# Will this change to a Trainium2 kernel pass its check?

The kernel runs 3 model parts in a row (eva02, sana, gemma270) on the 8 cores of one Trainium2 chip. It is written with Tile and Bass and kept as a source tree under src/, which a build step joins into one file. The check builds it, runs it in the instruction-level simulator with the race detector on, and compares the outputs with a reference. The source before the change passes.

## The change

~~~diff
--- a/src/common/arena.py
+++ b/src/common/arena.py
@@ -7,7 +7,7 @@
     "const": 10624,
     "ring": SLOT_BYTES * SLOTS,
     "early": 34816,
-    "mail": 15616,
+    "mail": 15680,
 }
 REGIONS["work"] = END - BASE - sum(REGIONS.values())
 def region_start(name):
--- a/src/common/exchange.py
+++ b/src/common/exchange.py
@@ -1,5 +1,5 @@
 from concourse.replica_groups import get_cc_xor_peer_info, get_hbm_peer
-from src.common.arena import WIDTH
+from src.common.arena import FP32, WIDTH
 ARMS, CORES = 128, 8
 ENGINES = 8
 def route_to_first(logical):
@@ -32,6 +32,9 @@
         m.nc.gpsimd.remote_dma_broadcast_einops(out, in_, remote_sem=there, local_sem=here, **pattern)
         self.sent[name] = (here, m.nc.gpsimd.remote_dma_broadcast_local_sem_inc, None)
         return (there, 16, None)
+    def hello(self):
+        out = self.box("hello", [128, 8, 2], FP32)
+        return self.spread("hello", out, self.m.const["zero"][:, 0:2], [self.m.const["ones_at"]], repeat="R p c -> S p R c")
     def to_peer(self, name, out, in_, after):
         m, g = self.m, self.m.nc.gpsimd
         there, here = self.semaphores(name)
--- a/src/eva02/attend.py
+++ b/src/eva02/attend.py
@@ -1,4 +1,5 @@
 from concourse import mybir
+from src.common import warm
 from src.eva02 import peaks
 OP = mybir.AluOpType
 ACT = mybir.ActivationFunctionType
@@ -58,10 +59,12 @@
 def run(m, L, cols, after_rows):
     for tile in range(8):
         peaks.find(m, L, 0, tile, 2 * (tile % 3))
+        warm.keep(m, 7, 1)
         if tile == 4:
             peaks.to_row(m, L, 0, 0, 6)
-    peaks.find(m, L, 1, 0, 4, False)
+    peaks.score(m, L, 1, 0, 4)
     peaks.to_row(m, L, 0, 1, 7)
+    peaks.reduce(m, L, 1, 0, 4, False)
     after_rows()
     scores(m, L, 0)
     scores(m, L, 1)
--- a/src/eva02/layer.py
+++ b/src/eva02/layer.py
@@ -15,7 +15,7 @@
         m.dve.mark(m.nc.vector.memset(L.zhT[0 : C.OLD, g, C.HID_KT - 1, :], 0.0))
 def begin(m, L):
     L.rstd_at, L.z_at, L.turned, L.hT_at = {}, {}, {}, {0: [], 1: []}
-    L.raw_at, L.products_at, L.turn_free, L.turns, L.arm_at, L.row_at, L.peak_at, L.mix_at = {}, {}, [None, None], 0, {}, {}, {}, {}
+    L.scored, L.raw_at, L.products_at, L.turn_free, L.turns, L.arm_at, L.row_at, L.peak_at, L.mix_at = {}, {}, {}, [None, None], 0, {}, {}, {}, {}
     L.p_at, L.p_free = [None] * 3, [None] * 3
 def projections(m, L, cols):
     act, dve = m.act, m.dve
--- a/src/eva02/peaks.py
+++ b/src/eva02/peaks.py
@@ -1,20 +1,24 @@
 from concourse import mybir
 OP = mybir.AluOpType
 ROW = (64, 0)
-def find(m, L, h, tile, pair, whole=True):
-    q, k, v = L.arm["q"], L.arm["k"], m.nc.vector
-    done = []
+def score(m, L, h, tile, pair):
+    q, k = L.arm["q"], L.arm["k"]
     for half in range(2):
         m.pe.wait(L.arm_at["q", tile // 4], L.arm_at["k", half])
         m.bank_wait(pair + half)
         rhs = k[:, h, half * 512 : half * 512 + 512]
-        done.append(m.pe.mark(m.nc.tensor.matmul(m.psum.bank(pair + half), q[:, h, tile * 128 : (tile + 1) * 128], rhs, start=True, stop=True)))
+        inst = m.nc.tensor.matmul(m.psum.bank(pair + half), q[:, h, tile * 128 : (tile + 1) * 128], rhs, start=True, stop=True)
+        L.scored[h, tile, half] = m.pe.mark(inst)
+def reduce(m, L, h, tile, pair, whole):
     for half in range(1 if whole else 2):
-        m.dve.wait(done[1] if whole else done[half])
+        m.dve.wait(L.scored[h, tile, 1 if whole else half])
         src = m.psum.banks(pair, 2).rearrange("p a b -> p (a b)") if whole else m.psum.bank(pair + half)
-        mark = m.dve.mark(v.tensor_reduce(L.peak[:, h, tile, half : half + 1], src, mybir.AxisListType.X, OP.max))
+        mark = m.dve.mark(m.nc.vector.tensor_reduce(L.peak[:, h, tile, half : half + 1], src, mybir.AxisListType.X, OP.max))
         m.bank_free(mark, *((pair, pair + 1) if whole else (pair + half,)))
     L.peak_at[h, tile] = mark
+def find(m, L, h, tile, pair, whole=True):
+    score(m, L, h, tile, pair)
+    reduce(m, L, h, tile, pair, whole)
 def to_row(m, L, h, half, bank):
     tiles = range(half * 4, half * 4 + 4)
     four = slice(half * 4, half * 4 + 4)
--- a/src/eva02/project.py
+++ b/src/eva02/project.py
@@ -26,7 +26,7 @@
         L.mo.piece(half, L.x1[:, cols], done)
         warm.keep(m, 7, 4, marks[half], done)
     L.mo.close(C.EPS)
-    warm.keep(m, 7, 4, L.mo.joined)
+    warm.keep(m, 7, 2, L.mo.joined)
 def turn_own(m, L, cols):
     m.act.wait(cols.ready)
     m.dve.wait(cols.ready)
--- a/src/sana/layer.py
+++ b/src/sana/layer.py
@@ -3,16 +3,18 @@
 def run(m, L, cols, rows, meanwhile):
     L.m1.close(C.EPS)
     warm.keep(m, 7, 4)
-    warm.keep(m, 7, 4, L.m1.joined)
+    warm.keep(m, 7, 2, L.m1.joined)
     norm_in.turned(m, L, cols)
     m.dve.mark(m.nc.vector.memset(L.part, 0.0))
     qkv.keys(m, L, rows)
     qkv.values(m, L, rows)
     qkv.state(m, L)
     got = mix.trade(m, L)
-    qkv.queries(m, L, cols)
+    qkv.queries(m, L, cols, meanwhile)
     mix.total(m, L, got)
-    meanwhile()
+    meanwhile(3)
+    warm.keep(m, 7, 4)
+    warm.keep(m, 7, 8, got)
     mix.shares(m, L)
     ffn.clear_old(m, L)
     project.project(m, L, rows)
--- a/src/sana/mix.py
+++ b/src/sana/mix.py
@@ -21,20 +21,17 @@
             rows, at = slice(32 * j, 32 * j + 32), slice(g * C.WITH_SUM, (g + 1) * C.WITH_SUM)
             inst[j] = t.matmul(m.psum.bank(j)[:, at], L.qT[rows, g, :], L.state[rows, at], start=True, stop=True)
     done = [m.pe.mark(i) for i in inst]
-    sums = [m.psum.bank(j, C.STATE).rearrange("p (g e) -> p g e", e=C.WITH_SUM) for j in range(4)]
-    for j in range(4):
-        m.dve.wait(done[j])
-        mark = m.dve.mark(v.tensor_scalar(L.den[:, j, :], sums[j][:, :, C.HEAD], C.MIX_EPS, None, OP.add))
-    m.dve.wait(mark)
+    sums = m.psum.banks(0, 4)[:, :, 0 : C.STATE].rearrange("p j (g e) -> p j g e", e=C.WITH_SUM)
+    m.dve.wait(*done)
+    m.dve.wait(m.dve.mark(v.tensor_scalar(L.den, sums[:, :, :, C.HEAD], C.MIX_EPS, None, OP.add)))
     m.dve.wait(m.dve.mark(v.reciprocal(L.den, L.den)))
-    out = L.mix.rearrange("p (g j e) -> p g j e", j=4, e=C.HEAD)
-    for j in range(4):
-        over = L.den[:, j, :].unsqueeze(2).to_broadcast([128, C.GROUPS, C.HEAD])
-        mark = m.dve.mark(v.tensor_tensor(out[:, :, j, :], sums[j][:, :, 0 : C.HEAD], over, OP.mult))
-        m.bank_free(mark, j)
+    out = L.mix.rearrange("p (g j e) -> p j g e", j=4, e=C.HEAD)
     L.mixT_at = []
-    for bank, lane, ks in ((4, m.act, range(0, 5)), (5, m.dve, range(5, 9))):
-        done = turn.blocks(m, bank, [L.mix[:, k * 128 : (k + 1) * 128] for k in ks], [mark])
-        src = m.psum.half_words(bank, len(ks) * 128).rearrange("p (k t) -> p k t", t=128)
-        L.mixT_at.append(turn.out_plain(m, lane, L.mixT[:, ks[0] : ks[-1] + 1, :], src, bank, done))
+    for bank, lane, a, b in ((4, m.act, 0, 4), (5, m.dve, 4, 9)):
+        over = L.den[:, :, a:b].unsqueeze(3).to_broadcast([128, 4, b - a, C.HEAD])
+        mark = m.dve.mark(v.tensor_tensor(out[:, :, a:b, :], sums[:, :, a:b, 0 : C.HEAD], over, OP.mult))
+        turned = turn.blocks(m, bank, [L.mix[:, k * 128 : (k + 1) * 128] for k in range(a, b)], [mark])
+        src = m.psum.half_words(bank, (b - a) * 128).rearrange("p (k t) -> p k t", t=128)
+        L.mixT_at += [turn.out_plain(m, lane, L.mixT[:, a:b, :], src, bank, turned)] * (b - a)
+    m.bank_free(mark, 0, 1, 2, 3)
 
--- a/src/sana/project.py
+++ b/src/sana/project.py
@@ -8,7 +8,7 @@
     for c in range(C.CHUNKS):
         w = m.stream.use(f"s_o{c}")
         a, b = c * C.CHUNK, (c + 1) * C.CHUNK
-        done = dense.group(m, c, C.CHUNK, lambda k: L.mixT[:, k, :], lambda k: w[:, k, :], range(C.KT), rows.row("sana_b_o", a, b), lambda k: L.mixT_at)
+        done = dense.group(m, c, C.CHUNK, lambda k: L.mixT[:, k, :], lambda k: w[:, k, :], range(C.KT), rows.row("sana_b_o", a, b), lambda k: L.mixT_at[k])
         m.stream.done(f"s_o{c}", done)
         m.dve.wait(done)
         for lo, hi in ((a, min(b, C.Y_WIDTH)), (C.Y_WIDTH, b)):
@@ -19,7 +19,7 @@
         L.m2.piece(c, L.x1[:, a:b], mark)
     warm.keep(m, 7, 4, mark)
     L.m2.close(C.EPS)
-    warm.keep(m, 7, 4, L.m2.joined)
+    warm.keep(m, 7, 2, L.m2.joined)
 def turned(m, L, cols):
     m.act.wait(cols.ready)
     m.dve.wait(cols.ready)
--- a/src/sana/qkv.py
+++ b/src/sana/qkv.py
@@ -34,7 +34,7 @@
     m.dve.wait(m.pe.mark(inst))
     L.part_at = m.dve.mark(m.nc.vector.tensor_copy(L.part[:, 0 : C.STATE], m.psum.bank(6, C.STATE)))
     m.bank_free(L.part_at, 6)
-def queries(m, L, cols):
+def queries(m, L, cols, between):
     L.qT_at = []
     for c in range(C.CHUNKS):
         w = m.stream.use(f"s_q{c}")
@@ -46,4 +46,5 @@
             mark = m.act.mark(m.nc.scalar.activation(L.qT[:, c * 3 + t, :], src, ACT.Relu, bias=cols.col("sana_b_q", c * 3 + t), scale=1.0))
         m.bank_free(mark, c)
         L.qT_at.append(mark)
+        between(c)
 
--- a/src/schedule.py
+++ b/src/schedule.py
@@ -40,6 +40,7 @@
         tokens.load_trig(m, E)
         tokens.load_all(m, E)
         consts.build(m)
+        hello = m.exchange.hello()
         for x in (cols, scols, gcols):
             x.clear()
         cols.load(m.act)
@@ -51,6 +52,7 @@
         attend.run(m, E, cols, rows.clear)
         m.preload("Silu")
         m.stream.issue(upto=m.stream.loads[14].name)
+        m.sp.wait(hello)
         load_cache(m, G, "k", E.early_free)
         tokens.load_own(m, E)
         rows.load(m.sp, ROWS)
@@ -65,10 +67,11 @@
         there = [m.exchange.to_first("y0", y0_all, E.y, E.y_at)]
     with m.section("sana"):
         m.preload("Gelu_apprx_tanh")
-        def while_state_travels():
-            gemma_tables.build(m, G, gcols)
-            for i in range(len(cache.GROUPS)):
-                cache.turn_keys(m, G, i, 3 + i % 4, (m.act, m.dve)[i % 2])
+        def while_state_travels(i):
+            if i == 3:
+                return gemma_tables.build(m, G, gcols)
+            for n in range(3 * i, 3 * i + 3):
+                cache.turn_keys(m, G, n, 4 + n % 3, m.dve)
         sana.run(m, S, scols, rows, while_state_travels)
         m.stream.issue()
         m.exchange.await_at_first(there[0], y0_all)
~~~

## Review

The diff adds hello in src/common/exchange.py, which broadcasts const "zero" after the mark ones_at, and widens the mail region in src/common/arena.py by 64 bytes. This look asks how box and spread place the tile, which semaphores they take, and who waits on the sender's side.

~~~text
$ cat -n src/common/exchange.py | sed -n '1,75p'
1	from concourse.replica_groups import get_cc_xor_peer_info, get_hbm_peer
2	from src.common.arena import WIDTH
3	ARMS, CORES = 128, 8
4	ENGINES = 8
5	def route_to_first(logical):
6	    peer = get_cc_xor_peer_info(logical, logical % CORES)
7	    mask, kept = peer.peer_dma_mask, 0
8	    for bit in range(16):
9	        if mask >> bit & 1 and kept.bit_count() < ENGINES:
10	            kept |= 1 << bit
11	    assert kept.bit_count() == ENGINES
12	    return peer.peer_pid, peer.peer_routing_id, kept
13	class Exchange:
14	    PAIR_ENGINES = 16
15	    def __init__(self, m):
16	        self.m = m
17	        self.at = 0
18	        self.sent = {}
19	    def box(self, name, shape, dtype):
20	        n = WIDTH[dtype]
21	        for d in shape[1:]:
22	            n *= d
23	        t = self.m.sbuf.place(name, shape, dtype, "mail", self.at)
24	        self.at += -(-n // 32) * 32
25	        return t
26	    def semaphores(self, name):
27	        return self.m.tc.alloc_semaphore(f"{name}_there"), self.m.tc.alloc_semaphore(f"{name}_here")
28	    def spread(self, name, out, in_, after, **pattern):
29	        m = self.m
30	        there, here = self.semaphores(name)
31	        m.pool.wait(*after)
32	        m.nc.gpsimd.remote_dma_broadcast_einops(out, in_, remote_sem=there, local_sem=here, **pattern)
33	        self.sent[name] = (here, m.nc.gpsimd.remote_dma_broadcast_local_sem_inc, None)
34	        return (there, 16, None)
35	    def to_peer(self, name, out, in_, after):
36	        m, g = self.m, self.m.nc.gpsimd
37	        there, here = self.semaphores(name)
38	        m.pool.wait(*after)
39	        for arm in g.switch_core_id(n=ARMS):
40	            peer = get_hbm_peer(arm.pa)
41	            assert peer.peer_dma_mask.bit_count() == self.PAIR_ENGINES
42	            g.remote_dma(out, in_, there, here, peer.peer_pid, peer.peer_routing_id, peer.peer_dma_mask)
43	        self.sent[name] = (here, self.PAIR_ENGINES, None)
44	        return (there, self.PAIR_ENGINES, None)
45	    def to_first(self, name, whole, in_, after):
46	        m, g = self.m, self.m.nc.gpsimd
47	        there, here = self.semaphores(name)
48	        m.pool.wait(*after)
49	        for arm in g.switch_core_id(n=ARMS):
50	            rank = arm.logical % CORES
51	            if rank:
52	                g.remote_dma(whole[rank * 128 : (rank + 1) * 128, :], in_, there, here, *route_to_first(arm.logical))
53	            else:
54	                g.sem_inc(here, ENGINES)
55	        self.sent[name] = (here, ENGINES, None)
56	        m.named.append(whole)
57	        return there
58	    def await_at_first(self, there, whole):
59	        m, s = self.m, self.m.nc.sync
60	        total = (CORES - 1) * ENGINES
61	        s.wait_ge(there, (s.partition_id() == 0) * total)
62	        s.clobber_nop([s.lower_ap(whole)])
63	        m.also[m.sp.mark(s.nop())] = [whole]
64	    def settle(self, *arrivals):
65	        self.m.pool.wait(*self.sent.values(), *arrivals)
~~~

Lines 19 to 34 place the box in region mail at a running offset rounded to 32 bytes and give each name its own two semaphores; line 65 waits the senders in settle. The diff's src/schedule.py hunk splits while_state_travels into four steps. This look asks where cache.GROUPS is used.

~~~text
$ cat -n src/schedule.py | sed -n '1,80p'
1	from src.common import consts, order
2	from src.common.arena import Shelf
3	from src.common.exchange import Exchange
4	from src.common.machine import Machine
5	from src.common.stream import Stream
6	from src.eva02 import attend, layer as eva02, project, tokens
7	from src.eva02.plan import Plan as EvaPlan, loads as eva_loads
8	from src.gemma270 import cache, layer as gemma, tables as gemma_tables
9	from src.gemma270.plan import Plan as GemmaPlan, cols as gemma_cols, load_cache, loads as gemma_loads
10	from src.sana import layer as sana, norm_in
11	from src.sana.plan import Plan as SanaPlan, loads as sana_loads
12	EVA_COLS = [("eva02_g_a", 8), ("eva02_b_a", 8), ("eva02_g_m", 8), ("eva02_b_m", 8), ("eva02_g_hid", 11), ("eva02_b_hid", 11), ("eva02_b_q", 1), ("eva02_b_k", 1), ("eva02_b_v", 1)]
13	SANA_COLS = [("sana_g_a", 9), ("sana_b_a", 9), ("sana_g_m", 9), ("sana_b_m", 9), ("sana_b_q", 9), ("sana_b_mup", 12)]
14	ROWS = [("eva02_b_gate", 0, 0), ("sana_b_o", 0, 1344), ("eva02_b_up", 32, 0), ("sana_b_mdown", 32, 1344)]
15	ROWS += [("sana_b_k", 64, 0), ("sana_b_v", 64, 1152), ("eva02_b_o", 96, 0), ("eva02_b_down", 96, 1024)]
16	def store(nc, out, sent, own):
17	    for rows, target in order.halves(own, order.blocks(out[:, :])[0]):
18	        nc.sync.dma_start(out=target, in_=rows)
19	    target = out[:, :].rearrange("(i s r) d -> i s r d", s=8, r=2)
20	    source = sent.rearrange("(s r i) d -> i s r d", s=8, r=2)
21	    nc.sync.dma_start(out=target[:, 1:8], in_=source[:, 1:8], cond=nc.sync.partition_id() == 0)
22	def program(tc, ins, outs):
23	    nc = tc.nc
24	    y0_all = nc.dram_tensor("y0_all", [1024, 1024], outs[0].dtype)[:, :]
25	    y1_all = nc.dram_tensor("y1_all", [1024, 1152], outs[0].dtype)[:, :]
26	    m = Machine(tc, ins)
27	    m.stream, m.exchange = Stream(m), Exchange(m)
28	    m.stream.plan(eva_loads(ins) + sana_loads(ins) + gemma_loads(ins))
29	    E = EvaPlan(m)
30	    S = SanaPlan(m, E.y)
31	    G = GemmaPlan(m, S.y)
32	    shelf = Shelf(m.sbuf, "c", "const")
33	    consts.place(m, shelf)
34	    cols = consts.Columns(m, shelf, "e", EVA_COLS)
35	    scols = consts.Columns(m, shelf, "s", SANA_COLS)
36	    gcols = consts.Columns(m, shelf, "g", gemma_cols())
37	    rows = consts.Rows(m, shelf, 2496)
38	    with m.section("eva02"):
39	        consts.load(m, m.act)
40	        tokens.load_trig(m, E)
41	        tokens.load_all(m, E)
42	        consts.build(m)
43	        for x in (cols, scols, gcols):
44	            x.clear()
45	        cols.load(m.act)
46	        eva02.begin(m, E)
47	        eva02.fill(m, E)
48	        tokens.tables(m, E)
49	        cols.turn(3)
50	        eva02.projections(m, E, cols)
51	        attend.run(m, E, cols, rows.clear)
52	        m.preload("Silu")
53	        m.stream.issue(upto=m.stream.loads[14].name)
54	        load_cache(m, G, "k", E.early_free)
55	        tokens.load_own(m, E)
56	        rows.load(m.sp, ROWS)
57	        scols.load(m.sp)
58	        gcols.load(m.sp)
59	        project.trade(m, E)
60	        scols.turn(3)
61	        gcols.turn(4)
62	        eva02.rest(m, E, cols, rows, lambda half, mark: norm_in.moments(m, S, half, mark))
63	        load_cache(m, G, "v", [E.recv_at])
64	        m.stream.issue(upto="s_up0")
65	        there = [m.exchange.to_first("y0", y0_all, E.y, E.y_at)]
66	    with m.section("sana"):
67	        m.preload("Gelu_apprx_tanh")
68	        def while_state_travels():
69	            gemma_tables.build(m, G, gcols)
70	            for i in range(len(cache.GROUPS)):
71	                cache.turn_keys(m, G, i, 3 + i % 4, (m.act, m.dve)[i % 2])
72	        sana.run(m, S, scols, rows, while_state_travels)
73	        m.stream.issue()
74	        m.exchange.await_at_first(there[0], y0_all)
75	    store(nc, outs[0], y0_all, E.y)
76	    with m.section("gemma270_attention"):
77	        m.preload("Exp")
78	        there.append(m.exchange.to_first("y1", y1_all, S.y, [S.y_at]))
79	        gemma.attention(m, G, S.y_at)
80	        m.exchange.await_at_first(there[1], y1_all)
~~~

Lines 66 to 72 show that the old code built the tables first and then turned len(cache.GROUPS) groups in banks 3 + i % 4, split over two engines; the new steps 0 to 2 take groups 3*i to 3*i+2 in banks 4 + n % 3, and step 3 builds the tables. This look at src/gemma270/cache.py, named by the cache import on line 8, asks how many groups exist and what turn_keys waits on.

~~~text
$ cat -n src/gemma270/cache.py | sed -n '1,60p'
1	from src.common import turn
2	from src.gemma270 import config as C
3	GROUPS = [(b, t, min(t + 4, C.TILES)) for b in range(C.SEQS) for t in range(0, C.TILES, 4)]
4	def turn_keys(m, L, group, bank, lane):
5	    b, t0, t1 = GROUPS[group]
6	    sources = [L.k[:, b, t, f, :] for t in range(t0, t1) for f in range(2)]
7	    done = turn.blocks(m, bank, sources, [L.kv_at["k", b]])
8	    src = m.psum.half_words(bank, len(sources) * 128)
9	    dst = L.k[:, b, t0:t1, :, :].rearrange("p t f e -> p (t f e)")
10	    L.keys_at = getattr(L, "keys_at", []) + [turn.out_plain(m, lane, dst, src, bank, done)]
~~~

Line 3 makes one group per sequence and per four tiles; line 7 hands kv_at["k", b] to turn.blocks as the mark to come after, and line 10 collects one mark per group into keys_at. Hazards so far: groups left unturned or an index past the end. This look asks for the values of SEQS, TILES, CHUNKS and KT, and who reads keys_at.

~~~text
$ grep -rnE '^ *(SEQS|TILES|CHUNKS|CHUNK|KT|GROUPS|STATE|HEAD|HEADS|WITH_SUM|KEYS|CACHE|WIDTH|D|DIM|MAX|LEN|OLD)\b.*=|^[A-Z_]+(, [A-Z_]+)+ = |keys_at|hello|ones_at|"mail"|"zero"|mixT_at|qT_at' src
src/sana/mix.py:15:    m.pe.wait(L.state_at, L.qT_at)
src/sana/mix.py:35:    L.mixT_at = []
src/sana/mix.py:39:        L.mixT_at.append(turn.out_plain(m, lane, L.mixT[:, ks[0] : ks[-1] + 1, :], src, bank, done))
src/sana/config.py:1:D, HID, HEADS, HEAD = 1152, 2880 // 2, 36, 32
src/sana/config.py:2:EPS, MIX_EPS = 1e-5, 1e-6
src/sana/config.py:3:KT = D // 128
src/sana/config.py:4:CHUNK = 384
src/sana/config.py:5:CHUNKS = D // CHUNK
src/sana/config.py:8:OLD = 128 * HID_KT - HID
src/sana/config.py:9:WITH_SUM = HEAD + 1
src/sana/config.py:10:GROUPS = HEADS // 4
src/sana/config.py:11:STATE = GROUPS * WITH_SUM
src/sana/project.py:11:        done = dense.group(m, c, C.CHUNK, lambda k: L.mixT[:, k, :], lambda k: w[:, k, :], range(C.KT), rows.row("sana_b_o", a, b), lambda k: L.mixT_at)
src/sana/qkv.py:16:        mark = m.act.mark(m.nc.scalar.activation(L.k[:, c * C.CHUNK : (c + 1) * C.CHUNK], m.psum.bank(c, C.CHUNK), ACT.Relu, bias=m.const["zero"][:, 0:1]))
src/sana/qkv.py:38:    L.qT_at = []
src/sana/qkv.py:48:        L.qT_at.append(mark)
src/common/norm.py:6:    m.pool.wait(m.dve.mark(m.nc.vector.tensor_scalar(out, var, eps, None, OP.add)), m.const["ones_at"])
src/common/arena.py:3:WIDTH = {FP32: 4, BF16: 2}
src/common/arena.py:4:BASE, END = 16512, 228320
src/common/arena.py:5:SLOT_BYTES, SLOTS = 7168, 15
src/common/arena.py:10:    "mail": 15616,
src/common/consts.py:18:    for name, n, dtype in (("ones", 128, BF16), ("ones32", 128, FP32), ("zero", 8, FP32), ("minus_half", 16, FP32), ("spare", 8, FP32)):
src/common/consts.py:30:    for name, value in (("ones", 1.0), ("ones32", 1.0), ("zero", 0.0), ("minus_half", -0.5)):
src/common/consts.py:31:        c["ones_at"] = m.pool.mark(nc.gpsimd.memset(c[name], value))
src/common/consts.py:32:    m.pool.wait(c["ones_at"])
src/common/exchange.py:3:ARMS, CORES = 128, 8
src/common/exchange.py:23:        t = self.m.sbuf.place(name, shape, dtype, "mail", self.at)
src/gemma270/config.py:1:D, HEADS, HEAD, FFN_OWN = 640, 4, 256, 256
src/gemma270/config.py:3:SEQS, CORES = 2, 8
src/gemma270/config.py:5:KT = D // 128
src/gemma270/config.py:6:TILES = PAST // 128
src/gemma270/rms.py:9:    m.pe.wait(after, m.const["ones_at"])
src/gemma270/ffn.py:31:    done = m.act.mark(m.nc.scalar.activation(flat, m.psum.bank(0, 2 * N), ACT.Gelu_apprx_tanh, bias=m.const["zero"][:, 0:1]))
src/gemma270/cache.py:3:GROUPS = [(b, t, min(t + 4, C.TILES)) for b in range(C.SEQS) for t in range(0, C.TILES, 4)]
src/gemma270/cache.py:10:    L.keys_at = getattr(L, "keys_at", []) + [turn.out_plain(m, lane, dst, src, bank, done)]
src/gemma270/attend.py:8:    m.pe.wait(L.q_at, *L.keys_at)
src/gemma270/attend.py:20:    m.pe.wait(done, m.const["ones_at"])
src/gemma270/attend.py:54:    L.p_at = m.act.mark(m.nc.scalar.activation(L.p.rearrange(flat), L.s.rearrange(flat), ACT.Exp, bias=m.const["zero"][:, 0:1], scale=C.SCORE_SCALE))
src/eva02/config.py:1:D, HIDDEN, HEADS, HEAD = 1024, 2688, 16, 64
src/eva02/config.py:2:TOKENS, CORES, OWN = 1024, 8, 128
(49 lines in all)
~~~

SEQS is 2 and CHUNKS is 1152 // 384 = 3, so steps 0 to 2 call turn_keys for n = 0 to 8, nine groups, while line 3 of cache.py makes an even number. PAST was not printed. This look asks for PAST, and for the lines of src/gemma270 that name kv_at, keys_at, turn_keys or GROUPS.

~~~text
$ grep -rnE 'PAST|kv_at|keys_at|turn_keys|GROUPS|L\.k\b|early|def out_plain' src/gemma270
src/gemma270/config.py:2:PAST = 2176
src/gemma270/config.py:6:TILES = PAST // 128
src/gemma270/plan.py:9:        self.k = s.place("g_k", [128, C.SEQS, C.TILES, 2, 128], BF16, "early", 0)
src/gemma270/plan.py:10:        self.v = s.place("g_v", [128, C.SEQS, C.TILES, 2, 128], BF16, "early", 17408)
src/gemma270/plan.py:63:    L.kv_at = getattr(L, "kv_at", {})
src/gemma270/plan.py:69:            L.kv_at[n, b] = batch.all
src/gemma270/cache.py:3:GROUPS = [(b, t, min(t + 4, C.TILES)) for b in range(C.SEQS) for t in range(0, C.TILES, 4)]
src/gemma270/cache.py:4:def turn_keys(m, L, group, bank, lane):
src/gemma270/cache.py:5:    b, t0, t1 = GROUPS[group]
src/gemma270/cache.py:6:    sources = [L.k[:, b, t, f, :] for t in range(t0, t1) for f in range(2)]
src/gemma270/cache.py:7:    done = turn.blocks(m, bank, sources, [L.kv_at["k", b]])
src/gemma270/cache.py:9:    dst = L.k[:, b, t0:t1, :, :].rearrange("p t f e -> p (t f e)")
src/gemma270/cache.py:10:    L.keys_at = getattr(L, "keys_at", []) + [turn.out_plain(m, lane, dst, src, bank, done)]
src/gemma270/attend.py:8:    m.pe.wait(L.q_at, *L.keys_at)
src/gemma270/attend.py:14:                inst = t.matmul(m.psum.bank(6)[:, at : at + 4], L.k[:, b, tile, f, :], L.q16[:, b, f, :], start=f == 0, stop=f == 1)
src/gemma270/attend.py:57:    m.pe.wait(L.p_at, L.kv_at["v", 0], L.kv_at["v", 1])
src/gemma270/qkv.py:33:    L.qkv_at = m.dve.mark(m.nc.vector.tensor_copy(L.qkv, m.psum.bank(3, 24).rearrange("p (j b) -> p j b", b=2)))
src/gemma270/qkv.py:34:    m.bank_free(L.qkv_at, 3)
src/gemma270/qkv.py:39:    done = rms.square(m, sq, x, L.qkv_at)
~~~

PAST is 2176, so TILES is 2176 // 128 = 17, five groups per sequence and ten in all; n = 0 to 8 leaves group 9, sequence 1 and tile 16, unturned. Line 14 of src/gemma270/attend.py reads L.k by tile. This look asks whether that read covers tile 16.

~~~text
$ cat -n src/gemma270/attend.py | sed -n '1,72p'
1	from concourse import mybir
2	from src.gemma270 import config as C
3	OP = mybir.AluOpType
4	ACT = mybir.ActivationFunctionType
5	T = C.TILES
6	def scores(m, L):
7	    t, v = m.nc.tensor, m.nc.vector
8	    m.pe.wait(L.q_at, *L.keys_at)
9	    m.bank_wait(6)
10	    for b in range(C.SEQS):
11	        for tile in range(T):
12	            at = (b * T + tile) * 4
13	            for f in range(2):
14	                inst = t.matmul(m.psum.bank(6)[:, at : at + 4], L.k[:, b, tile, f, :], L.q16[:, b, f, :], start=f == 0, stop=f == 1)
15	    L.s_at = m.pe.mark(inst)
16	    m.dve.wait(L.q_at)
17	    for b in range(C.SEQS):
18	        k = L.k16[:, :, b : b + 1].to_broadcast([128, 2, 4])
19	        done = m.dve.mark(v.tensor_tensor(L.prod[:, b, :, :], L.q16[:, b, :, :], k, OP.mult))
20	    m.pe.wait(done, m.const["ones_at"])
21	    m.bank_wait(5)
22	    for f in range(2):
23	        inst = t.matmul(m.psum.bank(5, 8).rearrange("p (b h) -> p b h", h=4), m.const["ones32"], L.prod[:, :, f, :], start=f == 0, stop=f == 1)
24	    m.dve.wait(m.pe.mark(inst))
25	    L.new_at = m.dve.mark(v.tensor_copy(L.s[:, :, T, :], m.psum.bank(5, 8).rearrange("p (b h) -> p b h", h=4)))
26	    m.bank_free(L.new_at, 5)
27	def softmax(m, L):
28	    t, v, dve = m.nc.tensor, m.nc.vector, m.dve
29	    past = m.psum.bank(6, 2 * T * 4).rearrange("p (b t h) -> p b t h", t=T, h=4)
30	    dve.wait(L.s_at)
31	    peak = L.peak.rearrange("p (b h) -> p b h", h=4)
32	    done = dve.mark(v.tensor_reduce(peak, past.rearrange("p b t h -> p b h t"), mybir.AxisListType.X, OP.max))
33	    m.pe.wait(done)
34	    m.bank_wait(3)
35	    turned = m.psum.bank(3)[0:8, 0:128]
36	    dve.wait(m.pe.mark(t.transpose(turned, L.peak, m.const["eye32"])))
37	    done = dve.mark(v.tensor_reduce(L.top[0:8, 0:1], turned, mybir.AxisListType.X, OP.max))
38	    m.bank_free(done, 3)
39	    dve.wait(done)
40	    diag = L.diag[0:8, 5, 0:8]
41	    m.pe.wait(dve.mark(v.tensor_scalar(diag, m.const["eye32"][0:8, 0:8], L.top[0:8, 0:1], None, OP.mult)))
42	    m.bank_wait(7)
43	    dve.wait(m.pe.mark(t.matmul(m.psum.bank(7, 8), m.const["ones32"][0:8, :], diag, start=True, stop=True)), L.new_at)
44	    top = L.sums.rearrange("p (b h) -> p b h", h=4)
45	    done = dve.mark(v.tensor_tensor(top, m.psum.bank(7, 8).rearrange("p (b h) -> p b h", h=4), L.s[:, :, T, :], OP.max))
46	    m.bank_free(done, 7)
47	    dve.wait(done)
48	    for b in range(2):
49	        dve.mark(v.tensor_tensor(L.s[:, b, 0:T, :], past[:, b, :, :], top[:, b, :].unsqueeze(1).to_broadcast([128, T, 4]), OP.subtract))
50	    done = dve.mark(v.tensor_tensor(L.s[:, :, T, :], L.s[:, :, T, :], top, OP.subtract))
51	    m.bank_free(done, 6)
52	    m.act.wait(done)
53	    flat = "p b t h -> p (b t h)"
54	    L.p_at = m.act.mark(m.nc.scalar.activation(L.p.rearrange(flat), L.s.rearrange(flat), ACT.Exp, bias=m.const["zero"][:, 0:1], scale=C.SCORE_SCALE))
55	def values(m, L):
56	    t, v, dve = m.nc.tensor, m.nc.vector, m.dve
57	    m.pe.wait(L.p_at, L.kv_at["v", 0], L.kv_at["v", 1])
58	    m.bank_wait(0)
59	    sums = m.psum.bank(0, 8 * T).rearrange("p (b t h) -> p b t h", t=T, h=4)
60	    for b in range(2):
61	        inst = t.matmul(sums[:, b, :, :], m.const["ones"], L.p[:, b, 0:T, :], start=True, stop=True)
62	    summed = m.pe.mark(inst)
63	    m.bank_wait(1)
64	    for b in range(2):
65	        for f in range(2):
66	            at = (b * 2 + f) * 4
67	            for tile in range(T):
68	                inst = t.matmul(m.psum.bank(1)[:, at : at + 4], L.v[:, b, tile, f, :], L.p[:, b, tile, :], start=tile == 0, stop=tile == T - 1)
69	    mixed = m.pe.mark(inst)
70	    dve.wait(summed)
71	    total = L.top.rearrange("p (b h) -> p b h", h=4)
72	    done = dve.mark(v.tensor_reduce(total, sums.rearrange("p b t h -> p b h t"), mybir.AxisListType.X, OP.add))
~~~

Memory is worked out from the source here. Work is END - BASE minus the other regions, 211808 - 10624 - 107520 - 34816 - 15680 = 43168 after the change against 43232 before. This look asks which tiles sit in work and how far the furthest reaches.

~~~text
$ grep -rnE '"work"|\.box\(|Shelf\(|def (place|take|keep|bank_wait|bank_free|banks|blocks|settle)|settle\(|assert ' src
src/sana/plan.py:8:        assert y0.tensor.manual_sbuf_range[0] == region_start("work") + Y0_AT
src/sana/plan.py:9:        w = Shelf(m.sbuf, "s", "work")
src/sana/plan.py:20:        w2 = Shelf(m.sbuf, "s", "work", mark)
src/sana/plan.py:24:        assert w2.at <= Y0_AT, w2.at
src/sana/plan.py:25:        w3 = Shelf(m.sbuf, "s", "work", mark)
src/sana/plan.py:29:        assert w3.at <= Y0_AT, w3.at
src/sana/plan.py:30:        self.hT_peer = m.exchange.box("s_hT_peer", [128, C.KT, 128], BF16)
src/sana/plan.py:31:        self.part_peer = m.exchange.box("s_part_peer", [128, C.D], BF16)
src/sana/plan.py:32:        self.shares = m.exchange.box("s_shares", [128, 8, C.SHARE], FP32)
src/sana/plan.py:33:        self.state = m.exchange.box("s_state", [128, 8 * C.SHARE], BF16)
src/schedule.py:32:    shelf = Shelf(m.sbuf, "c", "const")
src/schedule.py:85:        m.exchange.settle()
src/common/turn.py:4:def blocks(m, bank, sources, after=()):
src/common/warm.py:1:def keep(m, bank, count, *after):
src/common/arena.py:12:REGIONS["work"] = END - BASE - sum(REGIONS.values())
src/common/arena.py:25:        assert nc.sbuf_base == END, nc.sbuf_base
src/common/arena.py:26:    def place(self, name, shape, dtype, region, offset):
src/common/arena.py:30:        assert offset % 32 == 0 and offset + n <= REGIONS[region], f"{name}: {offset}+{n} > {REGIONS[region]}"
src/common/arena.py:54:    def banks(self, b, n):
src/common/order.py:2:def blocks(t):
src/common/machine.py:73:    def bank_wait(self, bank):
src/common/machine.py:75:    def bank_free(self, mark, *banks):
src/common/consts.py:12:def place(m, shelf):
src/common/consts.py:95:        assert i < n
src/common/exchange.py:11:    assert kept.bit_count() == ENGINES
src/common/exchange.py:41:            assert peer.peer_dma_mask.bit_count() == self.PAIR_ENGINES
src/common/exchange.py:64:    def settle(self, *arrivals):
src/gemma270/plan.py:11:        w = Shelf(s, "g", "work", 35840)
src/gemma270/plan.py:43:        self.all = m.exchange.box("g_all", [128, 8, C.KT, 2], FP32)
src/gemma270/plan.py:44:        self.parts = m.exchange.box("g_parts", [128, 8, C.KT * C.TOKENS], FP32)
src/build.py:87:            assert isinstance(n.ctx, ast.Load) and n.lineno == n.end_lineno, f"{at}: not supported"
src/build.py:181:    def place(name):
src/eva02/plan.py:9:        w = Shelf(s, "e", "work")
src/eva02/plan.py:26:        self.mixT = place("e_mixT", [128, C.TOKENS], BF16, "work", 38368)
src/eva02/plan.py:27:        self.own = place("e_own", [128, C.D], BF16, "work", 40416)
src/eva02/plan.py:28:        self.recv = m.exchange.box("e_recv", [128, 8, 128], BF16)
src/eva02/plan.py:29:        f = Shelf(s, "f", "work")
src/eva02/plan.py:32:        self.zT = [f.put("zT", [128, C.KT, 128], BF16), m.exchange.box("f_zT_peer", [128, C.KT, 128], BF16)]
src/eva02/plan.py:43:        self.half_peer = [m.exchange.box(f"f_half_peer{g}", [128, 2], FP32) for g in range(2)]
src/eva02/plan.py:44:        self.part_peer = m.exchange.box("f_part_peer", [128, C.D], BF16)
(41 lines in all)
~~~

e_own ends at 40416 + 2048 = 42464, assuming C.D 1024 in BF16, below 43168; the box rise of 64 equals the rise of mail. The shelf that begins at 35840 in src/gemma270/plan.py has 43168 - 35840 = 7328 bytes left. This look asks whether its tiles fit.

~~~text
$ cat -n src/gemma270/plan.py | sed -n '1,72p'
1	from src.common.arena import BF16, FP32, Shelf
2	from src.common.machine import Batch
3	from src.common.stream import Load
4	from src.gemma270 import config as C
5	class Plan:
6	    def __init__(self, m, y1):
7	        self.y1 = y1
8	        s = m.sbuf
9	        self.k = s.place("g_k", [128, C.SEQS, C.TILES, 2, 128], BF16, "early", 0)
10	        self.v = s.place("g_v", [128, C.SEQS, C.TILES, 2, 128], BF16, "early", 17408)
11	        w = Shelf(s, "g", "work", 35840)
12	        self.one_plus = w.put("one_plus", [128, 20], FP32)
13	        self.gain = w.put("gain", [128, 5, 2], FP32)
14	        self.rot = w.put("rot", [128, 2, 5, 2], FP32)
15	        self.xT = w.put("xT", [128, C.KT, 2], FP32)
16	        self.sq = w.put("sq", [128, 80], FP32)
17	        self.rstd = w.put("rstd", [128, 5], FP32)
18	        self.diag = w.put("diag", [128, 6, 16], FP32)
19	        self.tmp = w.put("tmp", [128, 80], FP32)
20	        self.h = w.put("h", [128, C.KT, 2], BF16)
21	        self.qkv = w.put("qkv", [128, 12, 2], FP32)
22	        self.a = w.put("a", [128, 5, 2, 2], FP32)
23	        self.b = w.put("b", [128, 5, 2, 2], FP32)
24	        self.q16 = w.put("q16", [128, 2, 2, 4], BF16)
25	        self.k16 = w.put("k16", [128, 2, 2], BF16)
26	        self.prod = w.put("prod", [128, 2, 2, 4], FP32)
27	        self.s = w.put("s", [128, 2, C.TILES + 1, 4], FP32)
28	        self.p = w.put("p", [128, 2, C.TILES + 1, 4], BF16)
29	        self.peak = w.put("peak", [128, 8], FP32)
30	        self.top = w.put("top", [128, 8], FP32)
31	        self.sums = w.put("sums", [128, 8], FP32)
32	        self.fresh = w.put("fresh", [128, 2, 2, 4], FP32)
33	        self.mix = w.put("mix", [128, 8, 2], BF16)
34	        self.y = w.put("y", [128, C.KT, 2], FP32)
35	        self.xm = w.put("xm", [128, C.KT, 2], FP32)
36	        self.h2 = w.put("h2", [128, C.KT, C.TOKENS], BF16)
37	        self.gelu = w.put("gelu", [128, 2, C.TOKENS], FP32)
38	        self.hid = w.put("hid", [128, 2, C.TOKENS], BF16)
39	        self.part = w.put("part", [128, C.KT, C.TOKENS], FP32)
40	        self.fin = w.put("fin", [128, C.KT, C.TOKENS], FP32)
41	        self.out16 = w.put("out16", [128, C.KT, C.TOKENS], BF16)
42	        self.rows = w.put("rows", [128, C.D], BF16)
43	        self.all = m.exchange.box("g_all", [128, 8, C.KT, 2], FP32)
44	        self.parts = m.exchange.box("g_parts", [128, 8, C.KT * C.TOKENS], FP32)
45	def cols():
46	    n = lambda x: "gemma270_" + x
47	    return [(n("g_a"), 5), (n("g_a2"), 5), (n("g_m"), 5), (n("g_m2"), 5), (n("g_qn"), 2), (n("g_kn"), 2), (n("cos"), 1), (n("sin"), 1)]
48	def ktiles(w, a, b, rows=None):
49	    lo, hi = rows or (0, w.shape[0])
50	    return w[lo:hi, a:b].rearrange("(k p) n -> p k n", p=128)
51	def loads(ins):
52	    w = {k: ins["gemma270_w_" + k] for k in ("q", "k", "v", "o", "gate", "up", "down")}
53	    return [
54	        Load("g_q0", [(0, [128, 5, 640], ktiles(w["q"], 0, 640))]),
55	        Load("g_q1k", [(0, [128, 5, 384], ktiles(w["q"], 640, 1024)), (1920, [128, 5, 256], ktiles(w["k"], 0, 256))]),
56	        Load("g_vg", [(0, [128, 5, 256], ktiles(w["v"], 0, 256)), (1280, [128, 5, 256], ktiles(w["gate"], 0, 256))]),
57	        Load("g_o0", [(0, [128, 5, 640], ktiles(w["o"], 0, 640, (0, 640)))]),
58	        Load("g_o1d", [(0, [128, 3, 640], ktiles(w["o"], 0, 640, (640, 1024))), (1920, [128, 2, 640], ktiles(w["down"], 0, 640))]),
59	        Load("g_up", [(0, [128, 5, 256], ktiles(w["up"], 0, 256))]),
60	    ]
61	def load_cache(m, L, which, after):
62	    m.sp.wait(*after)
63	    L.kv_at = getattr(L, "kv_at", {})
64	    for n, dst in ((which, getattr(L, which)),):
65	        for b in range(C.SEQS):
66	            batch = Batch(m.tc, f"cache_{n}{b}")
67	            src = m.ins[f"gemma270_{n}_past"][b, 0].rearrange("(t p) (f e) -> p t f e", p=128, f=2)
68	            batch.add(m.sp, dst[:, b, :, :, :].rearrange("p t f e -> p t (f e)"), src.rearrange("p t f e -> p t (f e)"))
69	            L.kv_at[n, b] = batch.all
~~~

The gemma tiles sum to under 7328 bytes at 32-byte rounding if TOKENS is SEQS * CORES = 16; its value is not printed, so this count rests on that assumption. Group 9 therefore stays as the leading risk. The diff also passes got from mix.trade to warm.keep. This look at src/sana/mix.py asks what got is, who waits for it, and what the new mix order leaves guarded.

~~~text
$ cat -n src/sana/mix.py | sed -n '1,41p'
1	from concourse import mybir
2	from src.common import turn
3	from src.sana import config as C
4	OP = mybir.AluOpType
5	def trade(m, L):
6	    return m.exchange.spread("shares", L.shares, L.part, [L.part_at], rearrange="R p (S c) -> S p R c")
7	def total(m, L, got):
8	    m.dve.wait(got)
9	    with m.nc.allow_low_precision("the sum is fp32, the result is a matmul operand"):
10	        inst = m.nc.vector.tensor_reduce(L.total, L.shares.rearrange("p r c -> p c r"), mybir.AxisListType.X, OP.add)
11	    L.state_at = m.exchange.spread("state", L.state, L.total, [m.dve.mark(inst)], repeat="R p c -> S p (R c)")
12	    m.stream.hold("s_down0", L.state_at)
13	def shares(m, L):
14	    v, t = m.nc.vector, m.nc.tensor
15	    m.pe.wait(L.state_at, L.qT_at)
16	    inst = [None] * 4
17	    for j in range(4):
18	        m.bank_wait(j)
19	    for g in range(C.GROUPS):
20	        for j in range(4):
21	            rows, at = slice(32 * j, 32 * j + 32), slice(g * C.WITH_SUM, (g + 1) * C.WITH_SUM)
22	            inst[j] = t.matmul(m.psum.bank(j)[:, at], L.qT[rows, g, :], L.state[rows, at], start=True, stop=True)
23	    done = [m.pe.mark(i) for i in inst]
24	    sums = [m.psum.bank(j, C.STATE).rearrange("p (g e) -> p g e", e=C.WITH_SUM) for j in range(4)]
25	    for j in range(4):
26	        m.dve.wait(done[j])
27	        mark = m.dve.mark(v.tensor_scalar(L.den[:, j, :], sums[j][:, :, C.HEAD], C.MIX_EPS, None, OP.add))
28	    m.dve.wait(mark)
29	    m.dve.wait(m.dve.mark(v.reciprocal(L.den, L.den)))
30	    out = L.mix.rearrange("p (g j e) -> p g j e", j=4, e=C.HEAD)
31	    for j in range(4):
32	        over = L.den[:, j, :].unsqueeze(2).to_broadcast([128, C.GROUPS, C.HEAD])
33	        mark = m.dve.mark(v.tensor_tensor(out[:, :, j, :], sums[j][:, :, 0 : C.HEAD], over, OP.mult))
34	        m.bank_free(mark, j)
35	    L.mixT_at = []
36	    for bank, lane, ks in ((4, m.act, range(0, 5)), (5, m.dve, range(5, 9))):
37	        done = turn.blocks(m, bank, [L.mix[:, k * 128 : (k + 1) * 128] for k in ks], [mark])
38	        src = m.psum.half_words(bank, len(ks) * 128).rearrange("p (k t) -> p k t", t=128)
39	        L.mixT_at.append(turn.out_plain(m, lane, L.mixT[:, ks[0] : ks[-1] + 1, :], src, bank, done))
~~~

The diff adds warm.keep on bank 7 with one matmul per tile inside attend.run and again with got, and lowers other counts. Independently of the mix lines, this look at src/common/machine.py asks how wait, mark, bank_wait and bank_free act, and whether waiting on a list or on a remote arrival is handled.

~~~text
$ cat -n src/common/machine.py | sed -n '1,80p'
1	from contextlib import contextmanager
2	from concourse import mybir
3	from src.common import arena
4	class Lane:
5	    def __init__(self, tc, engine, name):
6	        self.e = engine
7	        self.sem = tc.alloc_semaphore(f"{name}_count")
8	        self.n, self.seen, self.section = 0, {}, None
9	    def enter(self, section):
10	        self.n, self.section = 0, section
11	        self.seen = {k: v for k, v in self.seen.items() if k[1] is None}
12	    def mark(self, inst):
13	        inst.then_inc(self.sem, 1)
14	        self.n += 1
15	        return (self.sem, self.n, self.section)
16	    @property
17	    def so_far(self):
18	        return (self.sem, self.n, self.section)
19	    def wait(self, *marks):
20	        for m in marks:
21	            if isinstance(m, list):
22	                self.wait(*m)
23	            elif m is not None and m[2] in (None, self.section):
24	                sem, value, section = m
25	                key = (id(sem), section)
26	                if self.seen.get(key, 0) < value:
27	                    self.e.wait_ge(sem, value)
28	                    self.seen[key] = value
29	class Batch:
30	    def __init__(self, tc, name):
31	        self.sem = tc.alloc_semaphore(name)
32	        self.n = 0
33	    def add(self, lane, out, in_):
34	        lane.e.dma_start(out=out, in_=in_).then_inc(self.sem, 16)
35	        self.n += 16
36	    @property
37	    def all(self):
38	        return (self.sem, self.n, None)
39	class Machine:
40	    def __init__(self, tc, ins):
41	        nc = tc.nc
42	        self.tc, self.nc, self.ins = tc, nc, ins
43	        self.pe = Lane(tc, nc.tensor, "pe")
44	        self.act = Lane(tc, nc.scalar, "act")
45	        self.dve = Lane(tc, nc.vector, "dve")
46	        self.pool = Lane(tc, nc.gpsimd, "pool")
47	        self.sp = Lane(tc, nc.sync, "sp")
48	        self.lanes = (self.pe, self.act, self.dve, self.pool, self.sp)
49	        self.sbuf = arena.Sbuf(nc)
50	        self.psum = arena.Psum(nc)
51	        self.const = {}
52	        self.stream = None
53	        self.exchange = None
54	    @contextmanager
55	    def section(self, name):
56	        done = {}
57	        for lane in self.lanes:
58	            lane.enter(name)
59	        self.psum.free = [None] * 8
60	        before = {i.name for i in self.nc.all_instructions()}
61	        with self.tc.tile_critical(name=name, done=done):
62	            self.also, self.named = {}, []
63	            yield self
64	            body = [i for i in self.nc.all_instructions() if i.name not in before]
65	            mine = [*self.sbuf.touched(body), self.psum.t[:], *self.named]
66	            for lane in self.lanes[:4]:
67	                if lane.n:
68	                    done[(lane.sem, lane.n)] = mine
69	            for (sem, value, _), tensors in self.also.items():
70	                done[(sem, value)] = tensors
71	    def preload(self, function):
72	        self.nc.scalar.preload_act_table(getattr(mybir.ActivationFunctionType, function))
73	    def bank_wait(self, bank):
74	        self.pe.wait(self.psum.free[bank])
75	    def bank_free(self, mark, *banks):
76	        for b in banks:
77	            self.psum.free[b] = mark
~~~

Got is one (there, 16, None) tuple, which Lane.wait accepts; the new mix takes one DVE order, and bank_free of banks 0 to 3 carries the later mark. Still open are the warm and turn guards on banks 4 to 7. This look asks whether warm.keep, turn.blocks and turn.out_plain call bank_wait and bank_free.

~~~text
$ grep -rnE '^def (keep|blocks|out_plain|group)|bank_wait|bank_free|m\.pe\.wait|lane\.wait|def banks|\.mark\(|matmul|transpose' src/common
src/common/turn.py:4:def blocks(m, bank, sources, after=()):
src/common/turn.py:5:    m.pe.wait(m.const["eye_at"], *after)
src/common/turn.py:6:    m.bank_wait(bank)
src/common/turn.py:10:        inst = m.nc.tensor.transpose(out[0:n, i * 128 : i * 128 + src.shape[0]], src, m.const["eye"][0 : src.shape[0], 0 : src.shape[0]])
src/common/turn.py:11:    return m.pe.mark(inst)
src/common/turn.py:13:    lane.wait(after)
src/common/turn.py:21:        marks.append(lane.mark(inst))
src/common/turn.py:22:    m.bank_free(marks[-1], bank)
src/common/turn.py:24:def out_plain(m, lane, dst, src, bank, after):
src/common/turn.py:25:    lane.wait(after)
src/common/turn.py:27:    mark = lane.mark(inst)
src/common/turn.py:28:    m.bank_free(mark, bank)
src/common/norm.py:6:    m.pool.wait(m.dve.mark(m.nc.vector.tensor_scalar(out, var, eps, None, OP.add)), m.const["ones_at"])
src/common/norm.py:8:    return m.pool.mark(m.nc.gpsimd.tensor_tensor(out, out, half, OP.pow))
src/common/norm.py:17:        self.last = self.m.dve.mark(self.m.nc.vector.bn_stats(self.stats[:, i, :], view))
src/common/norm.py:22:        self.joined = m.dve.mark(v.bn_aggr(self.mv, self.stats.rearrange("p a b -> p (a b)")))
src/common/norm.py:26:        return self.m.dve.mark(self.m.nc.vector.tensor_scalar(out, in_, self.mv[:, 0:1], self.rstd, OP.subtract, OP.mult))
src/common/warm.py:1:def keep(m, bank, count, *after):
src/common/warm.py:2:    m.pe.wait(*after)
src/common/warm.py:3:    m.bank_wait(bank)
src/common/warm.py:5:        inst = m.nc.tensor.matmul(m.psum.bank(bank), m.const["eye"], m.const["spare_row"], start=True, stop=True)
src/common/warm.py:6:    m.bank_free(m.pe.mark(inst), bank)
src/common/arena.py:54:    def banks(self, b, n):
src/common/stream.py:33:        self.m.pe.wait(load.ready)
src/common/stream.py:37:        self.m.pe.wait(load.ready)
src/common/stream.py:50:                lane.wait(self.loads[i - arena.SLOTS].freed)
src/common/stream.py:51:            lane.wait(*load.after)
src/common/order.py:2:def blocks(t):
src/common/machine.py:73:    def bank_wait(self, bank):
src/common/machine.py:75:    def bank_free(self, mark, *banks):
src/common/consts.py:31:        c["ones_at"] = m.pool.mark(nc.gpsimd.memset(c[name], value))
src/common/consts.py:33:    m.pool.mark(nc.gpsimd.tensor_tensor(c["spare"][:, 0:1], c["ones32"][:, 0:1], c["minus_half"][:, 0:1], OP.pow))
src/common/consts.py:35:    m.dve.wait(m.dve.mark(nc.vector.memset(hot, 0.0)))
src/common/consts.py:37:        c["hot_at"] = m.dve.mark(nc.vector.memset(hot[32 * i : 32 * i + 1, i, :], 1.0))
src/common/consts.py:39:    c["eye_at"] = m.dve.mark(nc.vector.tensor_copy(c["pair"], c["raw"]))
src/common/consts.py:46:        self.zeroed = self.m.pool.mark(self.m.nc.gpsimd.memset(self.t, 0.0))
src/common/consts.py:49:        lane.wait(self.zeroed)
src/common/consts.py:58:        self.m.pe.wait(self.loaded, self.m.const["hot_at"])
src/common/consts.py:71:        self.zeroed = self.m.pool.mark(self.m.nc.gpsimd.memset(self.raw, 0.0))
src/common/consts.py:74:        lane.wait(self.zeroed)
(56 lines in all)
~~~

Both warm.keep and turn wait on the bank's last mark and free it afterwards, so banks 4 to 7 stay guarded there. Still open is the eva02 change that puts to_row between score and reduce. This look at src/eva02/peaks.py asks whether to_row waits on marks that reduce sets, or touches banks 4 and 5.

~~~text
$ cat -n src/eva02/peaks.py | sed -n '1,45p'
1	from concourse import mybir
2	OP = mybir.AluOpType
3	ROW = (64, 0)
4	def find(m, L, h, tile, pair, whole=True):
5	    q, k, v = L.arm["q"], L.arm["k"], m.nc.vector
6	    done = []
7	    for half in range(2):
8	        m.pe.wait(L.arm_at["q", tile // 4], L.arm_at["k", half])
9	        m.bank_wait(pair + half)
10	        rhs = k[:, h, half * 512 : half * 512 + 512]
11	        done.append(m.pe.mark(m.nc.tensor.matmul(m.psum.bank(pair + half), q[:, h, tile * 128 : (tile + 1) * 128], rhs, start=True, stop=True)))
12	    for half in range(1 if whole else 2):
13	        m.dve.wait(done[1] if whole else done[half])
14	        src = m.psum.banks(pair, 2).rearrange("p a b -> p (a b)") if whole else m.psum.bank(pair + half)
15	        mark = m.dve.mark(v.tensor_reduce(L.peak[:, h, tile, half : half + 1], src, mybir.AxisListType.X, OP.max))
16	        m.bank_free(mark, *((pair, pair + 1) if whole else (pair + half,)))
17	    L.peak_at[h, tile] = mark
18	def to_row(m, L, h, half, bank):
19	    tiles = range(half * 4, half * 4 + 4)
20	    four = slice(half * 4, half * 4 + 4)
21	    m.dve.wait(L.peak_at[h, tiles[-1]])
22	    first, second = L.peak[:, h, four, 0], L.peak[:, h, four, h]
23	    m.pe.wait(m.dve.mark(m.nc.vector.tensor_tensor(L.peak16[:, h, four], first, second, OP.max)))
24	    m.bank_wait(bank)
25	    row = slice(ROW[h], ROW[h] + 1)
26	    for i, t in enumerate(tiles):
27	        out = m.psum.bank(bank)[row, i * 128 : (i + 1) * 128]
28	        inst = m.nc.tensor.matmul(out, L.peak16[:, h, t : t + 1], m.const["eye"], start=True, stop=True)
29	    m.act.wait(m.pe.mark(inst), L.arm_filled)
30	    mark = m.act.mark(m.nc.scalar.copy(L.arm["q"][row, h, half * 512 : half * 512 + 512], m.psum.bank(bank)[row, :]))
31	    m.bank_free(mark, bank)
32	    L.row_at[h, half] = mark
~~~

to_row for head 0 waits on peak_at[0, 7], set before the head 1 score, and uses bank 7, so banks 4 and 5 are untouched and nothing there blocks. Group 9 of the key cache remains the hazard that likely fires.

## Verdict

1. The old src/schedule.py lines 70-71 turned every group of range(len(cache.GROUPS)). The new step i turns n = 3*i to 3*i+2, with between(c) called once for each of CHUNKS = 1152 // 384 = 3, so n is 0 to 8; step 3 builds only tables.
2. PAST 2176 // 128 gives TILES 17, five groups per sequence; SEQS 2 gives ten (cache.py line 3). Group 9, sequence 1 and tile 16, stays unturned.
3. gemma270/attend.py line 8 names the marks in keys_at, nine of them, but they carry section sana and Lane.wait skips marks of another section (machine.py line 23), so nothing blocks. Lines 11-14 still multiply tile 16 of sequence 1. PE waited on kv_at["k", 1] for earlier groups, so the bytes are loaded and no race arises, but they lie untransposed and 128 keys get wrong scores.
4. Memory: the hello box is 8*2*4 = 64 bytes, mail grows by 64; work keeps 43168 bytes, and the gemma tiles from 35840 fit if TOKENS is 16.
5. hello: own semaphores, 16 awaited as in the other spreads; the zero memset precedes ones_at on the pool. Its arrival count was not checked in the library and stays open, likely harmless.
6. Mix: DVE waits all four banks; banks 0-3 are freed by the later multiply; mixT_at gains 4 + 5 = 9 marks for KT 9.
7. Banks 4-7: turn.py lines 6 and 28 and warm.py lines 3 and 6 guard them; the to_row between score and reduce is for head 0 and needs no head 1 reduce.
8. Step 3 weighs most: wrong values, likely beyond tolerance, which was not read.

Forecast: wrong values.

## The check

~~~text
tile_stack_eva02_sana_gemma270.py: 42 modules, 1785 lines
Relative error of output 0 in the simulator: 4.702e-03
Relative error of output 1 in the simulator: 4.268e-03
Relative error of output 2 in the simulator: 9.070e-02
E   AssertionError: relative error 9.070423e-02 > 2e-2 in output 2
E   assert 0.09070423009335896 < 0.02
1 failed
~~~

## Finding the cause

The check printed that output 2 has relative error 9.07e-02 against a bound of 2e-2, while outputs 0 and 1 stay near 4e-03, which points to the gemma part alone. This look over the whole of src asks which lines call turn_keys or use while_state_travels and between in the changed source.

~~~text
$ grep -rnE 'turn_keys|while_state_travels|between|meanwhile|3 \* i|cache\.GROUPS' src
src/sana/layer.py:3:def run(m, L, cols, rows, meanwhile):
src/sana/layer.py:13:    qkv.queries(m, L, cols, meanwhile)
src/sana/layer.py:15:    meanwhile(3)
src/sana/qkv.py:37:def queries(m, L, cols, between):
src/sana/qkv.py:49:        between(c)
src/schedule.py:70:        def while_state_travels(i):
src/schedule.py:73:            for n in range(3 * i, 3 * i + 3):
src/schedule.py:74:                cache.turn_keys(m, G, n, 4 + n % 3, m.dve)
src/schedule.py:75:        sana.run(m, S, scols, rows, while_state_travels)
src/gemma270/cache.py:4:def turn_keys(m, L, group, bank, lane):
src/eva02/ffn.py:36:def down(m, L, rows, g, base, between=lambda half: None):
src/eva02/ffn.py:44:        between(half)
~~~

The grep over src shows one call of turn_keys, src/schedule.py line 74, and one call of between in qkv.queries, line 49, so groups 0 to 8 are turned and group 9 never is. The question is whether turning group 9 after group 8 brings output 2 within 2e-2.

The message names output 2, relative error 9.07e-02 against 2e-2. The change replaced the loop over range(len(cache.GROUPS)) by src/schedule.py line 73, range(3 * i, 3 * i + 3), called from src/sana/qkv.py line 49 for c = 0, 1, 2; CHUNKS is 1152 // 384 = 3, so n runs from 0 to 8. src/gemma270/cache.py line 3 makes 2 * 5 = 10 groups, since TILES is 2176 // 128 = 17. Group 9, tile 16 of sequence 1, keeps its loaded, untransposed layout. src/gemma270/attend.py line 8 waits for q_at; it also names the marks that keys_at holds, none of them from group 9, but Lane.wait skips them, since they carry section sana (src/common/machine.py line 23), and lines 11 to 14 multiply that tile as if turned, so 128 scores per head of sequence 1 are wrong.

~~~diff
--- a/src/schedule.py
+++ b/src/schedule.py
@@ -70,7 +70,7 @@
         def while_state_travels(i):
             if i == 3:
                 return gemma_tables.build(m, G, gcols)
-            for n in range(3 * i, 3 * i + 3):
+            for n in range(3 * i, len(cache.GROUPS) if i == 2 else 3 * i + 3):
                 cache.turn_keys(m, G, n, 4 + n % 3, m.dve)
         sana.run(m, S, scols, rows, while_state_travels)
         m.stream.issue()
~~~

The build and run likely finish without an ordering error, since group 9 takes bank 4 behind bank_wait and the same lane. Output 2 likely falls below 2e-2, near the error of the other outputs, while outputs 0 and 1 stay at 4.702e-03 and 4.268e-03.

~~~text
tile_stack_eva02_sana_gemma270.py: 42 modules, 1785 lines
Relative error of output 0 in the simulator: 4.702e-03
Relative error of output 1 in the simulator: 4.268e-03
Relative error of output 2 in the simulator: 5.590e-03
1 passed
~~~

## Why

In src/schedule.py, steps 0 to 2 of the change each turned three key-cache groups, from 3 * i to 3 * i + 2; step 3 built only tables. src/sana/qkv.py makes those three calls, one per chunk, so groups 0 to 8 were turned. src/gemma270/cache.py makes ten: two sequences of 17 tiles in steps of four. Group 9, tile 16 of sequence 1 in g_k, stayed untransposed. Line 8 of src/gemma270/attend.py waits for q_at and skips the marks in keys_at, which carry section sana, so the missing turn blocked nothing, and that tile was multiplied too. Output 2 had error 9.070e-02 against 2e-2. Extending only the last range to len(cache.GROUPS) gave 5.590e-03 and a pass, which isolates the cause. Here, loops ending at len(cache.GROUPS) turned every group and passed; three per chunk left one unturned and failed.

Read before the verdict: src/common/exchange.py:1-75, src/schedule.py:1-80, src/gemma270/cache.py:1-60, src/gemma270/attend.py:1-72, src/gemma270/plan.py:1-72, src/sana/mix.py:1-41, src/common/machine.py:1-80, src/eva02/peaks.py:1-45.
